# Will this change to a Trainium2 kernel pass its check?

The kernel runs 3 model parts in a row (tinyllama, hgrn, minicpm2) on the 8 cores of one Trainium2 chip. It is written with Tile and Bass and kept as a source tree under src/, which a build step joins into one file. The check builds it, runs it in the instruction-level simulator with the race detector on, and compares the outputs with a reference. The source before the change passes.

## The change

~~~diff
--- a/src/common/glu.py
+++ b/src/common/glu.py
@@ -49,26 +49,19 @@
             if self.box is not None and i % 2:
                 self.kit.line.gather(self.box[:, :, i - 1 : i + 1, :], self.hid[:, i - 1 : i + 1, :])
         return join
-class Parts:
-    def __init__(self, kit, hid, w_down, tiles, part, evac):
-        self.kit, self.hid, self.w, self.tiles, self.part, self.evac = kit, hid, w_down, tiles, part, evac
-    def steps(self):
-        return [lambda s=s: self.owner(s) for s in range(self.part.shape[1])]
-    def owner(self, s):
-        ps = self.kit.bank("acc", [P, 2, self.hid.shape[-1]])
-        for j in range(2):
-            col = (2 * s + j) * P
-            self.last = accumulate(self.kit.nc, ps[:, j, :], [(self.w.at(i, col, P), self.hid[:, i, :]) for i in range(len(self.tiles))])
-        moved = self.evac.copy(self.part[:, s], ps[:])
-        if s % 2 == 0:
-            self.moved = moved
+def parts(kit, name, hid, w_down, part):
+    tiles = range(hid.shape[1])
+    def group(s):
+        cols = [(2 * s + j) * P for j in range(2)]
+        return [(lambda bank, j=j: bank[:, j, :], [(w_down.at(i, col, P), hid[:, i, :]) for i in tiles]) for j, col in enumerate(cols)]
+    groups = [(group(s), part[:, s]) for s in range(part.shape[1])]
+    kit.pipeline.run(name, groups, [P, 2, hid.shape[-1]], [hid, *w_down.tiles], kit.boxes.hid)
 def close(kit, got, x1, out):
     nc = kit.nc
     ps = kit.bank("tr", list(x1.shape))
     for r in range(got.shape[1]):
-        done = nc.tensor.matmul(ps[:].rearrange("p j t -> p (j t)"), kit.consts.ident[:], got[:, r].rearrange("p j t -> p (j t)"), start=r == 0, stop=r == got.shape[1] - 1)
-    nc.vector.tensor_add(out, ps[:], x1)
-    return done
+        nc.tensor.matmul(ps[:].rearrange("p j t -> p (j t)"), kit.consts.ident[:], got[:, r].rearrange("p j t -> p (j t)"), start=r == 0, stop=r == got.shape[1] - 1)
+    return nc.vector.tensor_add(out, ps[:], x1)
 class Down:
     def __init__(self, kit, box, w_down, tiles, x1, out):
         self.kit, self.box, self.w, self.tiles, self.x1, self.out = kit, box, w_down, tiles, x1, out
--- a/src/common/kit.py
+++ b/src/common/kit.py
@@ -2,6 +2,7 @@
 from concourse import bass
 from concourse.expressions_rust import smin
 from src.common.consts import Consts, Vectors
+from src.common.pipeline import Pipeline
 from src.common.workspace import Ring
 @dataclass
 class Kit:
@@ -20,6 +21,7 @@
     def start(self):
         self.consts = Consts(self)
         self.vectors = Vectors(self)
+        self.pipeline = Pipeline(self.tc, self.banks)
         self.glu_ring = Ring(self.arena, "glu_both", "glu_act")
     def find_core(self):
         self.pid = self.nc.sync.partition_id()
--- /dev/null
+++ b/src/common/pipeline.py
@@ -0,0 +1,30 @@
+BANKS = 4
+class Pipeline:
+    def __init__(self, tc, banks):
+        self.tc, self.nc, self.banks = tc, tc.nc, banks
+        self.filled, self.by_dve, self.by_act = (tc.alloc_semaphore(f"pipe_{name}") for name in ("filled", "dve", "act"))
+    def run(self, name, groups, shape, reads, out):
+        nc = self.nc
+        ring = [self.banks.take("acc", shape) for _ in range(BANKS)]
+        n = len(groups)
+        done = {
+            (self.filled, n): [t[:] for t in reads],
+            (self.by_dve, (n + 1) // 2): [out[:], *[b[:] for b in ring[0::2]]],
+            (self.by_act, n // 2): [out[:], *[b[:] for b in ring[1::2]]],
+        }
+        with self.tc.tile_critical(name=name, done=done):
+            for i, (parts, dst) in enumerate(groups):
+                bank, emptied = ring[i % BANKS], self.by_act if i % 2 else self.by_dve
+                if i >= BANKS:
+                    nc.tensor.wait_ge(emptied, (i - BANKS) // 2 + 1)
+                for view, pairs in parts:
+                    for k, (lhsT, rhs) in enumerate(pairs):
+                        last = nc.tensor.matmul(view(bank), lhsT, rhs, start=k == 0, stop=k == len(pairs) - 1)
+                last.then_inc(self.filled, 1)
+                if i % 2:
+                    nc.scalar.wait_ge(self.filled, i + 1)
+                    nc.scalar.copy(dst, bank[:]).then_inc(emptied, 1)
+                else:
+                    nc.vector.wait_ge(self.filled, i + 1)
+                    nc.vector.tensor_copy(dst, bank[:]).then_inc(emptied, 1)
+
--- a/src/schedule.py
+++ b/src/schedule.py
@@ -37,8 +37,8 @@
         kit = Kit(tc, tc.nc, ins, outs, arena, Banks(psum), Stream(tc), mail, Line(tc, mail.all()))
         with tc.manual_schedule(engines={PE, POOL}):
             first_loads(kit)
-            parts = first_layer(kit)
-            second_layer(kit, parts)
+            first_layer(kit)
+            second_layer(kit)
             third_layer(kit)
 def first_loads(kit):
     push = kit.stream.push
@@ -74,25 +74,20 @@
     mark = wave[0]()
     push(t_ffn.down_loads(kit) + h_project.loads(kit) + h_oproj.loads(kit) + h_ffn.loads(kit), after=mark)
     steps.run(wave[1:])
-    parts = t_ffn.down(kit, 0)
-    steps.run(parts.steps())
-    t_ffn.deal(kit, 0)
-    return parts
-def second_layer(kit, parts):
+    t_ffn.down(kit, 0)
+def second_layer(kit):
     push = kit.stream.push
     wave = t_ffn.gate_up(kit, 1).wave_steps(4)
     steps.run(wave[:2])
-    h_enter.fold_gain(kit, behind=parts.moved)
     push(m_cache.key_loads(kit))
     steps.run(wave[2:3])
-    t_ffn.close(kit, 0)
+    h_enter.fold_gain(kit, behind=t_ffn.close(kit, 0))
     h_enter.send(kit, 0)
     push(m_qkv.loads(kit))
     steps.run(wave[3:])
     push(h_ffn.down_loads(kit))
     h_enter.send_sums(kit, 0)
-    steps.run(t_ffn.down(kit, 1).steps())
-    t_ffn.deal(kit, 1)
+    t_ffn.down(kit, 1)
     steps.run(h_project.steps(kit, 0))
     h_oproj.send(kit, 0, after=outputs.store_gathered(kit, 0, kit.kept["h_in"][0][0], kit.outs[0]))
     t_ffn.close(kit, 1)
--- a/src/tinyllama/ffn.py
+++ b/src/tinyllama/ffn.py
@@ -1,5 +1,4 @@
 from src.common import glu, norms
-from src.common.evac import Evac
 from src.common.stream import Load, strips
 from src.common.types import CORES, P
 from src.common.weights import Weights, rows, zipped
@@ -22,11 +21,9 @@
     kit.kept.setdefault("t_hid", []).append(hid)
     return glu.GateUp(kit, feed, kit.kept["t_w_gu"], HID_TILES, factors, hid)
 def down(kit, c):
-    part = kit.kept["t_part"] = kit.boxes.spare(c)
-    return glu.Parts(kit, kit.kept["t_hid"][c], kit.kept["t_w_down"], HID_TILES, part, Evac(kit.nc))
-def deal(kit, c):
-    got = kit.boxes.next(c)
-    kit.line.scatter(got, kit.kept.pop("t_part"))
+    part, got = kit.boxes.spare(c), kit.boxes.next(c)
+    glu.parts(kit, f"parts{c}", kit.kept["t_hid"][c], kit.kept["t_w_down"], part)
+    kit.line.scatter(got, part)
     kit.kept.setdefault("t_got", []).append(got)
 def close(kit, c):
     y = kit.take(f"t_y{c}")
~~~

## Review

The change replaces glu.Parts with a hand-synchronised Pipeline on a tile_critical block, three semaphores and a four-bank ring. In what order do the layers run in src/schedule.py, and which engines are on a manual schedule there?

~~~text
$ cat -n src/schedule.py | sed -n '1,80p'
1	from src.common import boxes, consts, outputs, steps, workspace
2	from src.common.arena import Arena
3	from src.common.banks import Banks
4	from src.common.chunks import COUNT
5	from src.common.evac import Evac
6	from src.common.exchange import Line
7	from src.common.kit import Kit
8	from src.common.outputs import Outputs
9	from src.common.stream import Stream
10	from src.common.types import PE, POOL
11	from src.hgrn import enter as h_enter
12	from src.hgrn import ffn as h_ffn
13	from src.hgrn import oproj as h_oproj
14	from src.hgrn import plan as h_plan
15	from src.hgrn import project as h_project
16	from src.hgrn import vectors as h_vectors
17	from src.minicpm2 import attention as m_attention
18	from src.minicpm2 import cache as m_cache
19	from src.minicpm2 import close as m_close
20	from src.minicpm2 import ffn as m_ffn
21	from src.minicpm2 import oproj as m_oproj
22	from src.minicpm2 import plan as m_plan
23	from src.minicpm2 import qkv as m_qkv
24	from src.minicpm2 import setup as m_setup
25	from src.tinyllama import attention as t_attention
26	from src.tinyllama import embed as t_embed
27	from src.tinyllama import ffn as t_ffn
28	from src.tinyllama import oproj as t_oproj
29	from src.tinyllama import plan as t_plan
30	from src.tinyllama import qkv as t_qkv
31	from src.tinyllama import vectors as t_vectors
32	def run(tc, ins, outs):
33	    plan = [*consts.PLAN, *workspace.PLAN, *boxes.PLAN, *outputs.PLAN, *t_plan.PLAN, *h_plan.PLAN, *m_plan.PLAN]
34	    with tc.sbuf_pool(name="arena", bufs=1) as sbuf, tc.psum_pool(name="banks", bufs=1) as psum:
35	        arena = Arena(sbuf, plan)
36	        mail = boxes.Boxes(arena)
37	        kit = Kit(tc, tc.nc, ins, outs, arena, Banks(psum), Stream(tc), mail, Line(tc, mail.all()))
38	        with tc.manual_schedule(engines={PE, POOL}):
39	            first_loads(kit)
40	            parts = first_layer(kit)
41	            second_layer(kit, parts)
42	            third_layer(kit)
43	def first_loads(kit):
44	    push = kit.stream.push
45	    push(t_embed.loads(kit))
46	    kit.start()
47	    t_embed.small_loads(kit)
48	    push(t_qkv.loads(kit))
49	    kit.find_core()
50	    push(t_oproj.loads(kit))
51	def first_layer(kit):
52	    push = kit.stream.push
53	    t_qkv.double_key(kit)
54	    t_embed.run(kit)
55	    t_qkv.run(kit)
56	    for layer in (t_vectors.add, h_vectors.add, m_setup.vectors):
57	        layer(kit)
58	    push(t_ffn.loads(kit))
59	    t_attention.start(kit)
60	    t_attention.scores(kit, 0)
61	    t_attention.scores(kit, 1)
62	    t_attention.mix(kit, 0)
63	    t_attention.scores(kit, 2)
64	    t_attention.mix(kit, 1)
65	    t_oproj.send(kit, 0)
66	    t_attention.mix(kit, 2)
67	    t_oproj.send(kit, 1)
68	    kit.vectors.finish()
69	    h_project.biases(kit)
70	    m_setup.matrices(kit)
71	    for c in range(COUNT):
72	        t_oproj.run(kit, c)
73	    wave = t_ffn.gate_up(kit, 0).wave_steps(4)
74	    mark = wave[0]()
75	    push(t_ffn.down_loads(kit) + h_project.loads(kit) + h_oproj.loads(kit) + h_ffn.loads(kit), after=mark)
76	    steps.run(wave[1:])
77	    parts = t_ffn.down(kit, 0)
78	    steps.run(parts.steps())
79	    t_ffn.deal(kit, 0)
80	    return parts
~~~

schedule.py line 3 imports src/common/banks.py, where the ring of four would be taken. How does take hand out a PSUM bank, and how many are there under each tag?

~~~text
$ cat -n src/common/banks.py | sed -n '1,11p'
1	from concourse import mybir
2	BANK_BYTES = 2048
3	RINGS = {"acc": (0, 1, 2, 3, 4, 5), "wide": (0, 2, 4), "tr": (6, 7)}
4	class Banks:
5	    def __init__(self, pool):
6	        self.pool, self.turn, self.count = pool, dict.fromkeys(RINGS, 0), 0
7	    def take(self, ring, shape, dtype=mybir.dt.float32):
8	        bank = RINGS[ring][self.turn[ring] % len(RINGS[ring])]
9	        self.turn[ring] += 1
10	        self.count += 1
11	        return self.pool.tile(list(shape), dtype, name=f"{ring}{self.count}", offset=bank * BANK_BYTES)
~~~

schedule.py line 1 also imports src/common/boxes.py; the change calls spare and next of it and uses an attribute hid. Where do these tiles lie, and is there an attribute hid on boxes at all?

~~~text
$ cat -n src/common/boxes.py | sed -n '1,36p'
1	from src.common.arena import Buf
2	from src.common.chunks import COUNT, HALF, WIDTH
3	from src.common.types import BF16, CORES, F32, P
4	HID_TILES = 8
5	PLAN = [
6	    *[Buf(f"box{c}{i}", (P, CORES * 2 * WIDTH), BF16, "start", "end") for c in range(COUNT) for i in range(2)],
7	    *[Buf(f"row_box{c}{i}", (CORES, WIDTH), F32, "start", "end") for c in range(COUNT) for i in range(2)],
8	    Buf("hid_box", (P, CORES * HID_TILES * WIDTH), BF16, "start", "end"),
9	]
10	class Boxes:
11	    def __init__(self, arena):
12	        self.wide = [[arena.take(f"box{c}{i}") for i in range(2)] for c in range(COUNT)]
13	        self.rows = [[arena.take(f"row_box{c}{i}") for i in range(2)] for c in range(COUNT)]
14	        self.hid = arena.take("hid_box")
15	        self.turn, self.row_turn = [0] * COUNT, [0] * COUNT
16	    def all(self):
17	        pairs = [box for kind in (self.wide, self.rows) for pair in kind for box in pair]
18	        return [box[:] for box in (*pairs, self.hid)]
19	    def next(self, c, width=WIDTH, parts=2):
20	        box = self.wide[c][self.turn[c] % 2]
21	        self.turn[c] += 1
22	        return box[:, 0 : CORES * parts * width].rearrange("p (r j t) -> p r j t", r=CORES, j=parts)
23	    def next_row(self, c):
24	        box = self.rows[c][self.row_turn[c] % 2]
25	        self.row_turn[c] += 1
26	        return box[:]
27	    def outputs(self):
28	        n = CORES * 2 * P
29	        flat = [self.hid[0:HALF, i * n : (i + 1) * n] for i in range(CORES * HID_TILES * WIDTH // n)]
30	        return [x.rearrange("p (r f) -> p r f", r=CORES) for x in flat]
31	    def spare(self, c):
32	        n = CORES * 2 * WIDTH
33	        return self.hid[:, c * n : (c + 1) * n].rearrange("p (r j t) -> p r j t", r=CORES, j=2)
34	    def hidden(self, first, tiles):
35	        lo, n = first * CORES * WIDTH, tiles * CORES * WIDTH
36	        return self.hid[:, lo : lo + n].rearrange("p (r i t) -> p r i t", r=CORES, i=tiles)
~~~

boxes.py gives hid as a whole arena tile at line 14, with spare(c) a slice of it at line 33; banks.py gives six acc slots. Pipeline allocates its semaphores once yet run happens for c=0 and c=1. Which docs lines speak of done, of a tile_critical's semaphores, or of how they start from zero again?

~~~text
$ grep -rnE 'done=|tile_critical.*(semaphore|clear|zero)|(semaphore|clear|zero).*tile_critical' docs
(library or docs, not printed)
~~~

02-tile.md's matches at lines 118 to 160 say that counts start at a section's entry and semaphores may be shared. What do lines 114 to 176 say of rebasing waits, of whole tiles listed, and of multiple keys?

~~~text
$ cat -n docs/trainium-docs/programming-models/02-tile.md | sed -n '114,176p'
(library or docs, not printed)
~~~

Lines 147 to 176 showed counts based at entry, increments held until the earlier section's count is complete, and true values and whole tiles as the kernel's duty. In glu.py close returned the last matmul, where the change returns the vector add. In src/tinyllama/ffn.py, what are hid and w_down, and what does close there pass back?

~~~text
$ cat -n src/tinyllama/ffn.py | sed -n '1,34p'
1	from src.common import glu, norms
2	from src.common.evac import Evac
3	from src.common.stream import Load, strips
4	from src.common.types import CORES, P
5	from src.common.weights import Weights, rows, zipped
6	from src.tinyllama.config import D, GU_PARTS, HID, HID_TILES, KT, REPEATED
7	STRIPS = 4
8	def loads(kit):
9	    kit.kept["t_w_gu"] = pair = [Weights(kit, f"t_w_{name}", KT, GU_PARTS) for name in ("gate", "up")]
10	    return zipped(*[w.loads((0, rows(kit.ins[f"tinyllama_w_{name}"])), count=2) for w, name in zip(pair, ("gate", "up"))])
11	def down_loads(kit):
12	    kit.kept["t_w_down"] = w = Weights(kit, "t_w_down", len(HID_TILES), len(HID_TILES))
13	    src, last = kit.ins["tinyllama_w_down"], w.tiles[-1]
14	    kit.nc.gpsimd.memset(last[0:REPEATED], 0.0)
15	    loads = [Load(tile, strips(tile[:, 0, :], src[lo : lo + P, :], STRIPS)) for tile, lo in zip(w.tiles, HID_TILES[:-1])]
16	    return loads + [Load(last, strips(last[REPEATED:P, 0, :], src[HID - P + REPEATED : HID, :], STRIPS))]
17	def gate_up(kit, c):
18	    gx_all, ss_all = kit.kept["t_feed"][c]
19	    rstd, hid = kit.take(f"t_rstd{c}"), kit.take(f"t_hid{c}")
20	    factors = norms.Factors(kit, ss_all, kit.take(f"t_rstd_col{c}"), rstd, D)
21	    feed = [(2 * r + j, gx_all[:, r, j, :]) for r in range(CORES) for j in range(2)]
22	    kit.kept.setdefault("t_hid", []).append(hid)
23	    return glu.GateUp(kit, feed, kit.kept["t_w_gu"], HID_TILES, factors, hid)
24	def down(kit, c):
25	    part = kit.kept["t_part"] = kit.boxes.spare(c)
26	    return glu.Parts(kit, kit.kept["t_hid"][c], kit.kept["t_w_down"], HID_TILES, part, Evac(kit.nc))
27	def deal(kit, c):
28	    got = kit.boxes.next(c)
29	    kit.line.scatter(got, kit.kept.pop("t_part"))
30	    kit.kept.setdefault("t_got", []).append(got)
31	def close(kit, c):
32	    y = kit.take(f"t_y{c}")
33	    kit.kept.setdefault("t_y", []).append(y)
34	    return glu.close(kit, kit.kept["t_got"][c], kit.kept["t_x1"][c][:], y[:])
~~~

ffn.py lines 12, 19 and 25 give w_down, hid and part. Also unread is what w_down.tiles holds and how at indexes it, since done lists those tiles and the matmuls read through at. Are all of the tiles in src/common/weights.py whole arena tiles?

~~~text
$ cat -n src/common/weights.py | sed -n '1,26p'
1	from src.common.arena import Buf
2	from src.common.stream import Load, strips
3	from src.common.types import BF16, P
4	def part_sizes(n, parts):
5	    return [(n * i // parts, n * (i + 1) // parts) for i in range(parts)]
6	def rows(w, p=P):
7	    return w.rearrange("(k p) n -> p k n", p=p)
8	def bufs(name, k, n, parts, born, dies, p=P):
9	    ends = [dies] * parts if isinstance(dies, str) else dies
10	    return [Buf(f"{name}.{i}", (p, b - a, n), BF16, born, ends[i]) for i, (a, b) in enumerate(part_sizes(k, parts))]
11	class Weights:
12	    def __init__(self, kit, name, k, parts, tiles=None):
13	        self.ranges = part_sizes(k, parts)
14	        self.tiles = tiles or [kit.take(f"{name}.{i}") for i in range(parts)]
15	        self.place = {kk: (i, kk - a) for i, (a, b) in enumerate(self.ranges) for kk in range(a, b)}
16	    def at(self, k, lo, n):
17	        i, kk = self.place[k]
18	        return self.tiles[i][:, kk, lo : lo + n]
19	    def loads(self, *sources, count=1):
20	        out = []
21	        for tile, (a, b) in zip(self.tiles, self.ranges):
22	            moves = [strips(tile[:, :, lo : lo + src.shape[-1]], src[:, a:b], count) for lo, src in sources]
23	            out.append(Load(tile, sum(moves, ())))
24	        return out
25	def zipped(*lists):
26	    return [load for group in zip(*lists) for load in group]
~~~

Weights and t_hid are whole tiles. The second layer calls h_enter.fold_gain with behind, now bound to the add of close(0) instead of parts.moved. What does src/hgrn/enter.py do with behind?

~~~text
$ cat -n src/hgrn/enter.py | sed -n '1,21p'
1	from src.common import norms
2	from src.common.exchange import ROWS
3	from src.common.types import ACT
4	from src.hgrn.config import KT
5	def fold_gain(kit, behind):
6	    w, gain = kit.kept["h_w_yuf"].tiles[0], kit.vectors.cols_of("h_g_a", KT)
7	    with kit.tc.issue_after(behind.ins):
8	        for k in range(KT):
9	            kit.nc.vector.tensor_scalar_mul(w[:, k, :], w[:, k, :], gain[:, k : k + 1])
10	def send(kit, c):
11	    y, sq = kit.kept["t_y"][c], kit.take(f"h_sq0{c}")
12	    kit.nc.scalar.activation(sq[:], y[:], ACT.Square)
13	    y_all = kit.boxes.next(c)
14	    kit.line.gather(y_all, y[:])
15	    kit.kept["h_ready"] = (y_all, sq)
16	def send_sums(kit, c):
17	    (y_all, sq), ss = kit.kept.pop("h_ready"), kit.take(f"h_ss0{c}")
18	    norms.square_sums(kit, [sq[:, j, :] for j in range(2)], ss[:])
19	    ss_all = kit.boxes.next_row(c)
20	    kit.line.gather(ss_all, ss[:], ROWS)
21	    kit.kept.setdefault("h_in", []).append((y_all, ss_all))
~~~

fold_gain scales h_w_yuf tiles[0] in place, and its place in the trace moves behind close(0). Which lines of src/hgrn/project.py read that weight, and are any traced before the new position?

~~~text
$ cat -n src/hgrn/project.py | sed -n '1,49p'
1	from src.common import norms
2	from src.common.matmul import accumulate
3	from src.common.types import ACT, ALU
4	from src.common.weights import Weights, rows
5	from src.hgrn.config import CH, CT, D, KT, OWNERS, SHIFT
6	def loads(kit):
7	    kit.kept["h_w_yuf"] = w = Weights(kit, "h_w_yuf", KT, 1)
8	    return w.loads(*[(i * CH, rows(kit.ins[f"hgrn_w_{name}"])) for i, name in enumerate("yuf")])
9	def biases(kit):
10	    half = kit.take("h_half_bias")
11	    c = kit.vectors.at["h_b_f"]
12	    kit.nc.vector.tensor_scalar(half[:], kit.vectors.cols[0:CT, c : c + 2], SHIFT, 0.5, ALU.add, ALU.mult)
13	    kit.kept["h_half_bias"] = half
14	def steps(kit, c):
15	    gy_all, ss_all = kit.kept["h_in"][c]
16	    rstd, mixT = kit.take(f"h_rstd0{c}"), kit.take(f"h_mixT{c}")
17	    factors = norms.Factors(kit, ss_all[0:OWNERS, :], kit.take(f"h_rstd0_col{c}"), rstd, D)
18	    kit.kept.setdefault("h_mixT", []).append(mixT)
19	    banks = {}
20	    out = []
21	    for m in range(2):
22	        out += [lambda m=m, i=i: group(kit, m, i, gy_all, factors, banks) for i in (2, 1, 0)]
23	        out.append(lambda m=m: scan(kit, c, m, [banks.pop((m, i)) for i in range(3)], rstd, mixT))
24	    return out
25	def group(kit, m, i, gy_all, factors, banks):
26	    w = kit.kept["h_w_yuf"]
27	    if m == 0 and i == 2:
28	        factors.sums()
29	    ps = banks[m, i] = kit.bank("acc", [CT, factors.out.shape[-1]])
30	    done = accumulate(kit.nc, ps[:], [(w.at(k, i * CH + m * CT, CT), gy_all[:, k // 2, k % 2, :]) for k in range(KT)])
31	    if m == 0 and i == 2:
32	        factors.spread()
33	        kit.kept["h_arrived"] = done
34	def scan(kit, c, m, ps, rstd, mixT):
35	    nc = kit.nc
36	    pre, side, keep, lose, feed = (kit.arena.again(f"h_{name}{m}") for name in ("pre", "side", "keep", "lose", "feed"))
37	    trail = kit.take(f"h_trail{m}_{c}")
38	    for i in range(3):
39	        nc.vector.tensor_mul(pre[:, i, :], ps[i][:], rstd[0:CT])
40	    nc.scalar.activation(side[:, 0], pre[:, 0, :], ACT.Silu)
41	    nc.scalar.activation(keep[:, 0], pre[:, 2, :], ACT.Tanh, bias=kit.kept["h_half_bias"][:, m : m + 1], scale=0.5)
42	    nc.vector.tensor_scalar(lose[:, 0], keep[:, 0], -0.5, 0.5, ALU.mult, ALU.add)
43	    nc.vector.tensor_scalar(keep[:, 0], keep[:, 0], 0.5, 0.5, ALU.mult, ALU.add)
44	    nc.vector.scalar_tensor_tensor(feed[:, 0], pre[:, 1, :], kit.vectors.col("h_b_u", m, CT), lose[:, 0], ALU.add, ALU.mult)
45	    before = kit.kept.get(f"h_state{m}")
46	    start = 0.0 if before is None else before[:, 0, -1:]
47	    nc.vector.tensor_tensor_scan(trail[:, 0], keep[:, 0], feed[:, 0], start, ALU.mult, ALU.add)
48	    kit.kept[f"h_state{m}"] = trail
49	    nc.vector.tensor_mul(mixT[:, m, :], trail[:, 0], side[:, 0])
~~~

project.py line 30 reads the weight later. Still open is the sharing of banks: banks.py line 11 takes its tiles at explicit offsets. What do lines 44 to 72 of 02-tile.md say of pool tiles with explicit offsets, their slots, and when a tile is released?

~~~text
$ cat -n docs/trainium-docs/programming-models/02-tile.md | sed -n '44,90p'
(library or docs, not printed)
~~~

By docs line 48, the first write of a tile placed by offset waits for the last use of the tiles written before it on the same bytes. Do docs say an increment on the last matmul covers the engine's earlier matmuls?

~~~text
$ grep -rnE '(complete|finish|retire)s? in (program )?order|accumulat.*(race|drain|then_inc)|then_inc.*(earlier|previous|last) |earlier (instructions|matmuls) (of|on) (the|that) (same )?engine|same engine.*drain' docs
(library or docs, not printed)
~~~

01-tensor-engine.md lines 405 and 427 and 02-psum.md line 210 say matmuls finish in issue order, so one increment on the last is sound. Not opened: semaphore id totals, outputs.py, and the internals of the collective. Does the run meet a hazard that the read lines do not show?

## Verdict

1. The change replaces per-instruction Tile waits in Parts (glu.py) by a done section: PE fills four acc banks, DVE empties even groups, ACT odd ones. fold_gain moves behind close(0).
2. Reuse of a ring bank: group i waits for (i-4)//2+1 copies by the engine that emptied group i-4; parities agree because the ring has four banks. The copies wait for filled i+1. Matmuls finish in issue order, by the docs.
3. Second section on the same semaphores: 02-tile.md 147 and 157 add the count at entry to body waits. Each semaphore is raised by one engine, so no other increment meets a wait.
4. Release: done lists hid and whole w_down tiles at filled n; hid_box under both copy semaphores; even banks under DVE, odd under ACT. The scatter therefore waits for all copies. spare(c) slices are disjoint (boxes.py 31-33).
5. Bank sharing: ring tiles lie on acc offsets (banks.py 3-11); by 02-tile.md 48 the first write of such a tile waits for the last use of the tiles written before it on the same bytes.
6. fold_gain stays ahead of the readers at project.py 30 (h_project.steps in second_layer); close now returns the DVE add, and second_layer discarded the old result.
7. The risk that weighs most is step 4. It closes on the listed tiles. Semaphore id totals and the collective's handling of hid_box stay open and are weighed as small.

Forecast: passes.

## The check

~~~text
tile_stack_tinyllama_hgrn_minicpm2.py: 47 modules, 1521 lines
Relative error of output 0 in the simulator: 4.787e-03
Relative error of output 1 in the simulator: 6.377e-03
Relative error of output 2 in the simulator: 6.137e-03
1 passed
~~~

## What the pass rests on

The run showed no hazard: one passed, with relative errors up to 6.377e-03. Safety likely rests on the PE wait for an emptied bank. Do the lines of src/common/pipeline.py hold any other wait between a copy out of a bank and the next matmul into it?

~~~text
$ cat -n src/common/pipeline.py | sed -n '1,30p'
1	BANKS = 4
2	class Pipeline:
3	    def __init__(self, tc, banks):
4	        self.tc, self.nc, self.banks = tc, tc.nc, banks
5	        self.filled, self.by_dve, self.by_act = (tc.alloc_semaphore(f"pipe_{name}") for name in ("filled", "dve", "act"))
6	    def run(self, name, groups, shape, reads, out):
7	        nc = self.nc
8	        ring = [self.banks.take("acc", shape) for _ in range(BANKS)]
9	        n = len(groups)
10	        done = {
11	            (self.filled, n): [t[:] for t in reads],
12	            (self.by_dve, (n + 1) // 2): [out[:], *[b[:] for b in ring[0::2]]],
13	            (self.by_act, n // 2): [out[:], *[b[:] for b in ring[1::2]]],
14	        }
15	        with self.tc.tile_critical(name=name, done=done):
16	            for i, (parts, dst) in enumerate(groups):
17	                bank, emptied = ring[i % BANKS], self.by_act if i % 2 else self.by_dve
18	                if i >= BANKS:
19	                    nc.tensor.wait_ge(emptied, (i - BANKS) // 2 + 1)
20	                for view, pairs in parts:
21	                    for k, (lhsT, rhs) in enumerate(pairs):
22	                        last = nc.tensor.matmul(view(bank), lhsT, rhs, start=k == 0, stop=k == len(pairs) - 1)
23	                last.then_inc(self.filled, 1)
24	                if i % 2:
25	                    nc.scalar.wait_ge(self.filled, i + 1)
26	                    nc.scalar.copy(dst, bank[:]).then_inc(emptied, 1)
27	                else:
28	                    nc.vector.wait_ge(self.filled, i + 1)
29	                    nc.vector.tensor_copy(dst, bank[:]).then_inc(emptied, 1)
~~~

Lines 1 to 29 show one wait on emptied, at line 19, and no other wait of PE in the body. Lines 25 and 28 only make the copies wait for PE. Does the run without lines 18 and 19 report a race between the matmuls of a later group and a copy out of the same bank?

Lines 18 and 19 of src/common/pipeline.py keep PE from filling a ring bank for group i until the copy of group i-4 has left it. Tile adds no waits between instructions of the body, and lines 25 and 28 order the copies behind PE but not PE behind the copies. Without the wait, the matmuls of group 4 write the bank that the DVE copy of group 0 reads, with nothing to order the two, so the race detector should report a data race in PSUM.

~~~diff
--- a/src/common/pipeline.py
+++ b/src/common/pipeline.py
@@ -15,8 +15,6 @@
         with self.tc.tile_critical(name=name, done=done):
             for i, (parts, dst) in enumerate(groups):
                 bank, emptied = ring[i % BANKS], self.by_act if i % 2 else self.by_dve
-                if i >= BANKS:
-                    nc.tensor.wait_ge(emptied, (i - BANKS) // 2 + 1)
                 for view, pairs in parts:
                     for k, (lhsT, rhs) in enumerate(pairs):
                         last = nc.tensor.matmul(view(bank), lhsT, rhs, start=k == 0, stop=k == len(pairs) - 1)
~~~

Data race: the build passes, then the simulator likely stops with RaceCondition between a PE matmul into a ring bank and the DVE or ACT copy that reads the earlier group from that bank.

~~~text
tile_stack_tinyllama_hgrn_minicpm2.py: 47 modules, 1519 lines
E   concourse.bass_interp.WorkerRaceCondition: Worker process crashed during simulation: 1 (exit code 1), 2 (exit code 1), 3 (exit code 1), 4 (exit code 1), 5 (exit code 1), 6 (exit code 1), 7 (exit code 1), 8 (exit code 1)
E   Worker 1 raised bass_rust.PsumBankConflict: PSUM bank conflict (core 0): PE WRITE(acc61_1096) and the earlier DVE READ(acc61_1096) both use PSUM bank 4, partitions 0-31, and nothing orders them: the earlier instruction is DVE instruction #105 and engine PE is only synchronized with DVE instructions through #104. Two engines may not access one 2048-byte PSUM bank within the same 32-partition quadrant at the same time, reads included and whether or not their bytes overlap (here partitions 0-127 on DVE and 0-127 on PE): the bank is one single-ported RAM per partition and the hardware does not arbitrate. On trn2 the NEFF runs to completion and NRT reports TRAINIUM_NC_ERROR_TYPE_PSUM_COLLISION (NRT_EXEC_COMPLETED_WITH_ERR, code 1004), a colliding read can return corrupted data and a colliding Activation or DVE write is mostly dropped; measured for every pairing of a PE write, an Activation read or write and a DVE read or write in one block, clean across quadrants and across banks. Order the two with a semaphore wait, or put them on different banks. (neuron-cc's scheduler fences such p
E   Prior Instruction I-1115 : DVE TensorCopy wait:S[Pool_sequencer_88]>=1 out=[dt.bfloat16@hid_box_108_set:[[12288, 128], [1, 384]]] in=[dt.float32@acc61_1096_set:[[384, 128], [1, 384]]]  update:S[pipe_dve]++1 layer=timed_kernel
E   Current Instruction I-1158 :  PE Matmult out=[dt.float32@acc61_1096_set:[[384, 128], [1, 192]]] in=[dt.bfloat16@t_hid0_786_set:[[1152, 128], [1, 192]], dt.bfloat16@t_w_down.0_851_set+1024:[[2048, 128], [1, 128]]] start_tensor_calc=True stop_tensor_calc=False tile_size=(128, 128) tile_position=(0, 0)  layer=timed_kernel
E   Prior READ AP: PhysicalAccessPattern(ap=[[384, 128], [1, 384]], offset=0, dtype=dt.float32, dynamic_ap_info=None, memref='acc61_1096', memsetref='acc61_1096_set', shape_register=None, bass_ap=None)
E   Current WRITE AP: PhysicalAccessPattern(ap=[[384, 128], [1, 192]], offset=0, dtype=dt.float32, dynamic_ap_info=None, memref='acc61_1096', memsetref='acc61_1096_set', shape_register=None, bass_ap=None)
E   Prior Instruction Traceback:
E     File "test_sim_stack_tinyllama_hgrn_minicpm2.py", line 1161, in test_tile_stack_tinyllama_hgrn_minicpm2
E       _rtest()
E     File "test_sim_stack_tinyllama_hgrn_minicpm2.py", line 867, in test_tile_stack_tinyllama_hgrn_minicpm2
E       _ret = tile_stack_tinyllama_hgrn_minicpm2_kernel(tc, ins, outs)
E     File "src/main.py:8, in tile_stack_tinyllama_hgrn_minicpm2_kernel
E       schedule__run(tc, ins, outs)
E     File "src/schedule.py:40, in schedule__run
E       schedule__first_layer(kit)
E     File "src/schedule.py:77, in schedule__first_layer
E       tinyllama_ffn__down(kit, 0)
E     File "src/tinyllama/ffn.py:25, in tinyllama_ffn__down
E       common_glu__parts(kit, f"parts{c}", kit.kept["t_hid"][c], kit.kept["t_w_down"], part)
E     File "src/common/glu.py:58, in common_glu__parts
E       kit.pipeline.run(name, groups, [common_types__P, 2, hid.shape[-1]], [hid, *w_down.tiles], kit.boxes.hid)
E     File "src/common/pipeline.py:27, in run
E       nc.vector.tensor_copy(dst, bank[:]).then_inc(emptied, 1)
E   Current Instruction Traceback:
E     File "test_sim_stack_tinyllama_hgrn_minicpm2.py", line 1161, in test_tile_stack_tinyllama_hgrn_minicpm2
E       _rtest()
E     File "test_sim_stack_tinyllama_hgrn_minicpm2.py", line 867, in test_tile_stack_tinyllama_hgrn_minicpm2
E       _ret = tile_stack_tinyllama_hgrn_minicpm2_kernel(tc, ins, outs)
E     File "src/main.py:8, in tile_stack_tinyllama_hgrn_minicpm2_kernel
E       schedule__run(tc, ins, outs)
E     File "src/schedule.py:40, in schedule__run
E       schedule__first_layer(kit)
E     File "src/schedule.py:77, in schedule__first_layer
E       tinyllama_ffn__down(kit, 0)
E     File "src/tinyllama/ffn.py:25, in tinyllama_ffn__down
E       common_glu__parts(kit, f"parts{c}", kit.kept["t_hid"][c], kit.kept["t_w_down"], part)
E     File "src/common/glu.py:58, in common_glu__parts
E       kit.pipeline.run(name, groups, [common_types__P, 2, hid.shape[-1]], [hid, *w_down.tiles], kit.boxes.hid)
E     File "src/common/pipeline.py:20, in run
E       last = nc.tensor.matmul(view(bank), lhsT, rhs, start=k == 0, stop=k == len(pairs) - 1)
E   (The other workers' errors are in this exception's `raised`, and on stderr.)
1 failed
~~~

## Why

In `src/common/pipeline.py`, PE fills four `acc` banks in turn. From group 4 on, line 19 makes PE wait on `pipe_dve` or `pipe_act` until the copy of group i-4 has left the bank; lines 25 and 28 make the copies wait for `pipe_filled`. The changed kernel passed. Without lines 18 and 19 it built, then stopped with WorkerRaceCondition: worker 1 raised PsumBankConflict between a PE write to `acc61_1096` and the earlier DVE read of it, with nothing ordering the two. That run removes the wait for both copy engines, and its message shows the DVE half; it does not test the ACT half separately, the `done` lists, the semaphores shared by both sections, or the moved `fold_gain`.

In these runs, PE's refill of an `acc` bank held where it was ordered behind the earlier read of that bank, and failed where that order was removed.

Read before the verdict: src/schedule.py:1-80, src/common/banks.py:1-11, src/common/boxes.py:1-36, docs/trainium-docs/programming-models/02-tile.md:114-176, src/tinyllama/ffn.py:1-34, src/common/weights.py:1-26, src/hgrn/enter.py:1-21, src/hgrn/project.py:1-49, docs/trainium-docs/programming-models/02-tile.md:44-90.
